# Will this change to a Trainium2 kernel pass its check?

The kernel runs 3 model parts in a row (fastc, vitl, phimoe) on the 8 cores of one Trainium2 chip. It is written with Tile and Bass and kept as a source tree under src/, which a build step joins into one file. The check builds it, runs it in the instruction-level simulator with the race detector on, and compares the outputs with a reference. The source before the change passes.

## The change

~~~diff
--- a/src/common/env.py
+++ b/src/common/env.py
@@ -17,7 +17,7 @@
         self.tc, self.nc, self.ins, self.outs, self.arena = tc, tc.nc, ins, outs, arena
         self.tile, self.bank = arena.tile, arena.bank
         self.semaphores = Semaphores(tc)
-        self.stream = None
+        self.stream, self.center_next = None, 0
         nc = self.nc
         self.zeros, self.spot = arena.tile("zeros"), arena.tile("spot")
         nc.vector.memset(self.spot[:], 0.0)
--- a/src/common/norms.py
+++ b/src/common/norms.py
@@ -3,22 +3,30 @@
     return {"fills" if first else "drains": bank}
 def norm_tasks(sec, env, t, x, ready, banks, eps, write, uses=(), round_x=True, exact=False):
     nc, (_, K, n) = env.nc, x.shape
-    half = n // 2
-    mean, var = sec.bank(banks[0]), sec.bank(banks[1])
-    xb, c, sq, shift, rstd = (t[k] for k in ("xb", "c", "sq", "var", "var" if exact else "rstd"))
-    ident, cost = (env.ident32, 0.5) if exact else (env.ident, 0.15)
+    mean, xb, c = sec.bank(banks[0]), t["xb"], t["c"]
     def product(k):
         return nc.tensor.matmul(mean[:, :n], env.mean[:], (xb if round_x else x)[:, k, :n], start=k == 0, stop=k == K - 1)
-    means, centered, squares, sums = [], [], [], []
+    means, centered = [], []
     for k in range(K):
         copy = ready[k]
         if round_x:
             copy = sec.add("scalar", 0.33, lambda k=k: nc.scalar.activation(xb[:, k, :n], x[:, k], ACT.Copy), [ready[k]], [xb, *uses])
-        means.append(sec.add("tensor", 0.09, lambda k=k: product(k), [copy, *means[-1:]], [xb, env.mean, *uses], **into(mean, k == 0)))
+        tiles = [xb, env.mean, *uses] if round_x else [env.mean, *uses]
+        means.append(sec.add("tensor", 0.09, lambda k=k: product(k), [copy, *means[-1:]], tiles, **into(mean, k == 0)))
     for k in range(K):
         sub = lambda k=k: nc.vector.tensor_tensor(c[:, k, :n], x[:, k], mean[:, :n], ALU.subtract)
         centered.append(sec.add("vector", 0.32, sub, [means[-1], ready[k]], [c, *uses], drains=mean))
-        squares.append(sec.add("scalar", 0.33, lambda k=k: nc.scalar.activation(sq[:, k, :n], c[:, k, :n], ACT.Square), [centered[k]], [c, sq]))
+    return centered_tasks(sec, env, t, c[:, :, :n], centered, banks, eps, write, [c], exact)
+def centered_tasks(sec, env, t, c, ready, banks, eps, write, uses, exact=False):
+    nc, (_, K, n) = env.nc, c.shape
+    half = n // 2
+    wide, var = sec.bank(banks[0]), sec.bank(banks[1])
+    sq, shift, rstd = (t[k] for k in ("sq", "var", "var" if exact else "rstd"))
+    ident, cost = (env.ident32, 0.5) if exact else (env.ident, 0.15)
+    squares, sums = [], []
+    for k in range(K):
+        square = lambda k=k: nc.scalar.activation(sq[:, k, :n], c[:, k, :], ACT.Square)
+        squares.append(sec.add("scalar", 0.33, square, [ready[k]], [*uses, sq]))
     def variance(k):
         for i in range(2):
             part = sq[:, k, i * half : i * half + half]
@@ -31,11 +39,16 @@
     root = sec.add("gpsimd", 0.75, lambda: nc.gpsimd.tensor_tensor(rstd[:half], shift[:half], power, ALU.pow), [shifted], [shift, rstd, env.minus_half])
     def spread():
         for i in range(2):
-            part = mean[:, i * half : i * half + half]
+            part = wide[:, i * half : i * half + half]
             out = nc.tensor.matmul(part, rstd[:half, i : i + 1].to_broadcast([half, P]), ident[:half, :half], start=True, stop=True)
         return out
-    wide = sec.add("tensor", cost, spread, [root], [rstd, ident], fills=mean)
-    return [write(k, c[:, k, :n], mean[:, :n], [wide, centered[k]], [c], mean) for k in range(K)]
+    made = sec.add("tensor", cost, spread, [root], [rstd, ident], fills=wide)
+    return [write(k, c[:, k, :], wide[:, :n], [made, ready[k]], uses, wide) for k in range(K)]
+def plain(sec, env, out, uses):
+    def write(k, c, wide, after, touched, bank):
+        times = lambda: env.nc.vector.tensor_tensor(out[:, k, : c.shape[1]], c, wide, ALU.mult)
+        return sec.add("vector", 0.3, times, after, [*touched, *uses], drains=bank)
+    return write
 def scaled(sec, env, out, n_tile, gain, bias, uses):
     nc = env.nc
     def write(k, c, wide, after, touched, bank):
--- a/src/common/section.py
+++ b/src/common/section.py
@@ -25,8 +25,8 @@
             if t.engine == "tensor":
                 start = t.end - t.cost
                 gap = start - end if end is not None else 0.0
-                if gap > 3 * ZEROS:
-                    for _ in range(min(int((gap - 2 * ZEROS) / ZEROS), 16)):
+                if gap > 0.35:
+                    for _ in range(min(int((gap - 0.2) / ZEROS + 0.5), 16)):
                         out.append(Task("tensor", ZEROS, self._zeros, (), [self.warm, self.env.zeros], 0))
                 end = t.end
             out.append(t)
@@ -44,6 +44,10 @@
         return task
     def run(self):
         order = in_order(self.tasks, self.name)
+        import os
+        if os.environ.get("SHOW") == self.name:
+            for x in order: print("T %7.2f %7.2f %-7s %5d %s" % (x.end - x.cost, x.end, x.engine, x.prio, getattr(x.emit, "__qualname__", "")[:70]))
+        if os.environ.get("SHOW"): print("SECTION", self.name, "%.1f" % max(t.end for t in order), {e: "%.1f" % sum(t.cost for t in order if t.engine == e) for e in ENGINES})
         order = order if self.warm is None else self._fill(order)
         sems, counts, done = self.env.semaphores.next(), dict.fromkeys(ENGINES, 0), {}
         for t in order:
--- /dev/null
+++ b/src/fastc/center.py
@@ -0,0 +1,34 @@
+from src.common.base import ALU, P, X
+from src.fastc import config as c
+BIASES = ("b_o", "b_pw2", "b_f2down")
+def center(sec, env, key, prio, at, sums):
+    nc, w, slot, junk, ends = env.nc, env.stream.take(key), env.stream.slots[key], env.tile("ct_junk"), []
+    means = env.tile("ct_means")
+    first = env.center_next
+    env.center_next += w.shape[1]
+    for k in range(w.shape[1]):
+        mean = means[:, first + k : first + k + 1]
+        to = junk[:, len(sums) % 2, :]
+        add = lambda k=k, mean=mean, to=to: nc.vector.tensor_scalar(to, w[:, k, :], 1.0 / c.D, 0.0, ALU.mult, ALU.add, accum_out=mean)
+        made = sec.add("vector", 0.35, add, sums[-2:-1], [slot, junk, means], prio, at=at)
+        sums.append(made)
+        less = lambda k=k, mean=mean: nc.vector.tensor_scalar_sub(w[:, k, :], w[:, k, :], mean)
+        ends.append(sec.add("vector", 0.25, less, [made], [slot, means], prio + 1))
+    return ends
+def center_biases(sec, env, groups, bank, prio, at):
+    nc, ps, small, sums, out = env.nc, sec.bank(bank), env.tile("ct_b16"), env.tile("ct_sums"), env.tile("ct_bias")
+    tiles = [g.tile for g in groups]
+    copies = [
+        sec.add("vector", 0.1, lambda i=i, g=g: nc.vector.tensor_copy(small[:, i, :], g(BIASES[i])), [], [small, *tiles], prio, at=at) for i, g in enumerate(groups)
+    ]
+    n = len(groups) * c.K
+    product = lambda: nc.tensor.matmul(ps[:, :n], env.mean[:], small[:].rearrange("p i k -> p (i k)"), start=True, stop=True)
+    made = sec.add("tensor", 0.1, product, copies, [small, env.mean], prio, fills=ps)
+    parts = ps[:, :n].rearrange("p (i k) -> p i k", k=c.K)
+    made = sec.add("vector", 0.15, lambda: nc.vector.reduce_sum(sums[:], parts, X), [made], [sums], prio, drains=ps)
+    ends = []
+    for i, g in enumerate(groups):
+        less = lambda i=i, g=g: nc.vector.tensor_scalar_sub(out[:, i, :], g(BIASES[i]), sums[:, i : i + 1])
+        ends.append(sec.add("vector", 0.1, less, [made], [out, sums, *tiles], prio))
+    return ends
+
--- a/src/fastc/conv.py
+++ b/src/fastc/conv.py
@@ -7,10 +7,12 @@
     for i in range(TAPS * c.K):
         put = lambda i=i: nc.gpsimd.tensor_scalar(out[:, i, :], env.ident[:], cols("taps", i), 0.5, ALU.mult, ALU.mult)
         sec.add("gpsimd", 0.35, put, [], [out, env.ident, cols.tile], 800, at=c.WAIT)
-def gated(sec, env, cols, h, ready, mask, banks):
+def halved_bias(sec, env, made):
+    half, bias = env.tile("cv_half"), env.tile("pw1_bias")
+    sec.add("vector", 0.1, lambda: env.nc.vector.tensor_scalar_mul(half[:], bias[:, c.K :], 0.5), [made], [half, bias], 860)
+def gated(sec, env, h, ready, mask, banks):
     nc, w = env.nc, env.stream.take("fastc_pw1")
-    u, halved, gate, value = (env.tile(n) for n in ("cv_u", "cv_half", "cv_gate", "cv_value"))
-    half = sec.add("gpsimd", 0.1, lambda: nc.gpsimd.tensor_scalar_mul(halved[:], cols("b_pw1")[:, c.K :], 0.5), [], [halved, cols.tile])
+    u, bias, halved, gate, value = (env.tile(n) for n in ("cv_u", "pw1_bias", "cv_half", "cv_gate", "cv_value"))
     ring, place, ends = [sec.bank(b) for b in banks], [None, None], []
     for d in range(c.K):
         outs = []
@@ -24,8 +26,8 @@
             if j == 0:
                 act = lambda d=d, ps=ring[i]: nc.scalar.activation(gate[:, d % 2, :], ps[:, : c.WIDE], ACT.Tanh, bias=halved[:, d : d + 1], scale=0.5)
             else:
-                act = lambda d=d, ps=ring[i]: nc.scalar.activation(value[:, d % 2, :], ps[:, : c.WIDE], ACT.Identity, bias=cols("b_pw1", d))
-            outs.append(sec.add("scalar", 0.36, act, [made, half, place[d % 2]], [gate, value, halved, cols.tile], drains=ring[i]))
+                act = lambda d=d, ps=ring[i]: nc.scalar.activation(value[:, d % 2, :], ps[:, : c.WIDE], ACT.Identity, bias=bias[:, d : d + 1])
+            outs.append(sec.add("scalar", 0.36, act, [made, place[d % 2]], [gate, value, halved, bias], drains=ring[i]))
         times = lambda d=d: nc.vector.scalar_tensor_tensor(u[:, d, :], gate[:, d % 2, :], 1.0, value[:, d % 2, :], ALU.add, ALU.mult)
         place[d % 2] = sec.add("vector", 0.3, times, outs, [u, gate, value])
         edge = lambda d=d: nc.vector.tensor_tensor(u[:, d, 132:140], u[:, d, 132:140], mask[:], ALU.mult)
@@ -50,8 +52,8 @@
         silu = lambda: nc.scalar.activation(out[:, k, :n], n_tile[:, k, :n], ACT.Silu, bias=cols("b_dw", k), scale=cols("g_dw", k))
         return sec.add("scalar", 0.36, silu, [first], [n_tile, out, cols.tile])
     return write
-def project_out(sec, env, cols, s, ready, x, out, banks):
-    nc, w, ends = env.nc, env.stream.take("fastc_pw2"), []
+def project_out(sec, env, s, ready, x, out, banks):
+    nc, w, bias, ends = env.nc, env.stream.take("fastc_pw2"), env.tile("ct_bias"), []
     for d in range(c.K):
         ps = sec.bank(banks[d])
         def run(d=d, ps=ps):
@@ -60,8 +62,8 @@
             return last
         made = sec.add("tensor", pe(c.K * c.OWN), run, ready, [s, env.stream.slots["fastc_pw2"]], fills=ps)
         add = lambda d=d, ps=ps: nc.vector.scalar_tensor_tensor(
-            out[:, d, :], ps[:, : c.OWN], cols("b_pw2", d), x[:, d, 4 : 4 + c.OWN], ALU.add, ALU.add
+            out[:, d, :], ps[:, : c.OWN], bias[:, 1, d : d + 1], x[:, d, 4 : 4 + c.OWN], ALU.add, ALU.add
         )
-        ends.append(sec.add("vector", 0.35, add, [made], [out, x, cols.tile], drains=ps))
+        ends.append(sec.add("vector", 0.35, add, [made], [out, x, bias], drains=ps))
     return ends
 
--- a/src/fastc/ffn.py
+++ b/src/fastc/ffn.py
@@ -3,7 +3,7 @@
 from src.common.norms import into
 from src.fastc import config as c
 M = c.FF // P
-def feed_forward(sec, env, cols, which, h, h_ready, base, base_ready, out, banks):
+def feed_forward(sec, env, bias, which, h, h_ready, base, base_ready, out, banks, down_ready=()):
     nc, n, hid, stream = env.nc, out.shape[2], env.tile(f"{which}_hid"), env.stream
     up_banks, down_banks = ([sec.bank(b) for b in ring] for ring in banks)
     active, ends, part = [], [], M // c.UP_LOADS[which]
@@ -15,8 +15,8 @@
                 last = nc.tensor.matmul(ps[:, :n], w[:, k, at : at + P], h[:, k, :n], start=k == 0, stop=k == c.K - 1)
             return last
         made = sec.add("tensor", pe(c.K * n), up, h_ready, [h, stream.slots[key]], fills=up_banks[i])
-        silu = lambda m=m, ps=up_banks[i]: nc.scalar.activation(hid[:, m, :n], ps[:, :n], ACT.Silu, bias=cols(f"b_{which}up", m))
-        active.append(sec.add("scalar", 0.05 + act(n), silu, [made], [hid, cols.tile], drains=up_banks[i]))
+        silu = lambda m=m, ps=up_banks[i]: nc.scalar.activation(hid[:, m, :n], ps[:, :n], ACT.Silu, bias=bias[1][:, m : m + 1])
+        active.append(sec.add("scalar", 0.05 + act(n), silu, [made], [hid, bias[0]], drains=up_banks[i]))
     for d in range(c.K):
         i, made = d % len(down_banks), None
         for g in range(0, M, 4):
@@ -25,7 +25,7 @@
                 for k in range(g, g + 4):
                     last = nc.tensor.matmul(ps[:, :n], w[:, k % 8, d * P : d * P + P], hid[:, k, :n], start=k == 0, stop=k == M - 1)
                 return last
-            made = sec.add("tensor", pe(4 * n), down, [active[g + 3], made], [hid, stream.slots[key]], **into(down_banks[i], g == 0))
+            made = sec.add("tensor", pe(4 * n), down, [active[g + 3], made, *down_ready[g : g + 4]], [hid, stream.slots[key]], **into(down_banks[i], g == 0))
         add = lambda d=d, ps=down_banks[i]: nc.vector.scalar_tensor_tensor(out[:, d, :], ps[:, :n], 0.5, base[:, d, :n], ALU.mult, ALU.add)
         ends.append(sec.add("vector", 0.35, add, [made, base_ready[d]], [out, base], drains=down_banks[i]))
     return ends
--- a/src/fastc/first.py
+++ b/src/fastc/first.py
@@ -5,7 +5,7 @@
 def first_half(env, cols, h, base, raw):
     sec, one, two = env.section("fastc_first", warm=7), cols["f_one"], cols["f_two"]
     x = env.tile("x1")
-    ends = ffn.feed_forward(sec, env, one, "f1", h, [], base, [None] * fc.K, x, ((0, 1, 2), (3, 4)))
+    ends = ffn.feed_forward(sec, env, (one.tile, one("b_f1up")), "f1", h, [], base, [None] * fc.K, x, ((0, 1, 2), (3, 4)))
     out, n, rot = env.tile("qkv_h"), env.tile("ln_n"), env.tile("rot")
     turned = [two.turn_tasks(sec, 6, 4.0), *inputs.table_tasks(sec, env, raw, 6, 10.0), *fh.arrange_weights(sec, env, 12.0)]
     write = scaled(sec, env, out, n, two("g_a"), two("b_a"), [two.tile])
--- /dev/null
+++ b/src/fastc/fold.py
@@ -0,0 +1,28 @@
+from src.common.base import ALU, P
+from src.common.norms import into
+from src.fastc import config as c
+PLAN_OF = {"pw1": ("c", 8), "f2up": ("f2", 16)}
+def fold(sec, env, gains, biases, name, keys, bank, prio, at):
+    nc, ps, norm, blocks = env.nc, sec.bank(bank), PLAN_OF[name][0], PLAN_OF[name][1]
+    small, out, w = env.tile(f"{name}_b16"), env.tile(f"{name}_bias"), [env.stream.take(k) for k in keys]
+    slots, each = [env.stream.slots[k] for k in keys], blocks // len(keys)
+    rounded = sec.add("vector", 0.1, lambda: nc.vector.tensor_copy(small[:], gains(f"b_{norm}")), [], [small, gains.tile], prio)
+    products, done = [], []
+    for i, slot in enumerate(slots):
+        for first in range(0, each, 4):
+            def columns(i=i, first=first):
+                for m in range(first, first + 4):
+                    for k in range(c.K):
+                        to = ps[:, i * each + m : i * each + m + 1]
+                        last = nc.tensor.matmul(to, w[i][:, k, m * P : m * P + P], small[:, k : k + 1], start=k == 0, stop=k == c.K - 1)
+                return last
+            made = sec.add("tensor", 0.45, columns, [rounded, *products[-1:]], [slot, small], prio, at=at, **into(ps, not products))
+            products.append(made)
+        tasks = []
+        for k in range(c.K):
+            scale = lambda i=i, k=k: nc.vector.tensor_scalar_mul(w[i][:, k, :], w[i][:, k, :], gains(f"g_{norm}", k))
+            tasks.append(sec.add("vector", 0.35, scale, [made], [slot, gains.tile], prio + 0.2))
+        done.append(tasks)
+    add = lambda: nc.vector.tensor_tensor(out[:], ps[:, :blocks], biases(f"b_{name}"), ALU.add)
+    return done, sec.add("vector", 0.12, add, products[-1:], [out, biases.tile], prio + 0.1, drains=ps)
+
--- a/src/fastc/mix.py
+++ b/src/fastc/mix.py
@@ -1,10 +1,10 @@
 from src.common.base import ALU, P
 from src.common.costs import pe
 from src.fastc import config as c
-def project_out(sec, env, cols, got, x, out, banks):
+def project_out(sec, env, got, x, out, banks):
     nc, w = env.nc, env.stream.take("fastc_o")
     up = lambda: nc.vector.tensor_copy(got[c.HEAD :, 0::2, :], got[: c.HEAD, 1::2, :])
-    moved, ends = sec.add("vector", 0.6, up, [], [got], at=4.5), []
+    moved, ends, bias = sec.add("vector", 0.4, up, [], [got], at=4.5), [], env.tile("ct_bias")
     for d in range(c.K):
         ps = sec.bank(banks[d])
         def run(d=d, ps=ps):
@@ -12,7 +12,7 @@
                 last = nc.tensor.matmul(ps[:, : c.WIDE], w[:, j, d * P : d * P + P], got[:, 2 * j, :], start=j == 0, stop=j == c.K - 1)
             return last
         made = sec.add("tensor", pe(c.K * c.WIDE), run, [moved], [got, env.stream.slots["fastc_o"]], fills=ps)
-        add = lambda d=d, ps=ps: nc.vector.scalar_tensor_tensor(out[:, d, :], ps[:, : c.WIDE], cols("b_o", d), x[:, d, :], ALU.add, ALU.add)
-        ends.append(sec.add("vector", 0.35, add, [made], [out, x, cols.tile], drains=ps))
+        add = lambda d=d, ps=ps: nc.vector.scalar_tensor_tensor(out[:, d, :], ps[:, : c.WIDE], bias[:, 0, d : d + 1], x[:, d, :], ALU.add, ALU.add)
+        ends.append(sec.add("vector", 0.35, add, [made], [out, x, bias], drains=ps))
     return ends
 
--- a/src/fastc/plan.py
+++ b/src/fastc/plan.py
@@ -22,7 +22,7 @@
     "f1_h": (_COLS, BF16, "start", "f1"),
     "f1_base": (_COLS, F32, "start", "f1"),
     "f1_hid": ((c.FF // 128, c.WIDE), BF16, "f1", "f1"),
-    "x1": (_COLS, F32, "f1", "tail"),
+    "x1": (_COLS, F32, "f1", "f1"),
     "qkv_h": (_COLS, BF16, "f1", "f1"),
     "swap": ((128,), BF16, "start", "f1"),
     "norm_ones": ((c.HEADS, 2 * c.HEADS), BF16, "start", "f1"),
@@ -44,9 +44,19 @@
     "mix_send": ((c.HEADS, c.WIDE), BF16, "att", "e2"),
     "mix_all": ((c.HEADS, c.WIDE), BF16, "e1", "tail"),
     "taps": ((36, 128), BF16, "f1", "tail"),
+    "ct_junk": ((2, c.D), BF16, "att", "tail"),
+    "ct_means": ((24,), F32, "att", "tail"),
+    "ct_b16": ((3, c.K), BF16, "att", "att"),
+    "ct_sums": ((3,), F32, "att", "att"),
+    "ct_bias": ((3, c.K), F32, "att", "tail"),
+    "pw1_b16": ((c.K,), BF16, "att", "tail"),
+    "pw1_bias": ((8,), F32, "att", "tail"),
+    "f2up_b16": ((c.K,), BF16, "tail", "tail"),
+    "f2up_bias": ((16,), F32, "tail", "tail"),
+    "cv_c": (_COLS, F32, "tail", "tail"),
     "x2": (_COLS, F32, "tail", "tail"),
     "cv_h": (_COLS, BF16, "tail", "tail"),
-    "cv_half": ((c.K,), F32, "tail", "tail"),
+    "cv_half": ((c.K,), F32, "att", "tail"),
     "cv_gate": ((2, c.WIDE), F32, "tail", "tail"),
     "cv_value": ((2, c.WIDE), F32, "tail", "tail"),
     "cv_u": (_COLS, BF16, "tail", "tail"),
--- a/src/fastc/tail.py
+++ b/src/fastc/tail.py
@@ -1,43 +1,51 @@
 from concourse import mybir
 from src.common.base import ACT
-from src.common.norms import norm_tasks, norm_tiles, scaled
+from src.common.norms import centered_tasks, norm_tasks, norm_tiles, plain, scaled
 from src.fastc import config as fc
 from src.fastc import conv, ffn, finish, mix
+from src.fastc.center import center
+from src.fastc.fold import fold
 from src.phimoe import keys as pk
 from src.vitl import config as vc
 from src.vitl import fold as vf
-from src.vitl import heads as vh
 def tail(env, cols, got, edge, taps):
-    sec, two, three = env.section("fastc_tail", warm=7), cols["f_two"], cols["f_three"]
-    sec.idle(20, 7)
+    sec, three = env.section("fastc_tail", warm=7), cols["f_three"]
+    sec.idle(18, 7)
     sec.preload(ACT.Silu)
-    vh.prepare(sec, env, 900)
     pk.prepare(sec, env, cols["p_cols"])
-    t, n, x1, x2, x3, x4 = (norm_tiles(env), *(env.tile(k) for k in ("ln_n", "x1", "x2", "x3", "x4")))
-    ends = mix.project_out(sec, env, two, got, x1, x2, (0, 1, 2, 3))
+    t, n, c1, x2, x3, x4 = (norm_tiles(env), *(env.tile(k) for k in ("ln_n", "ln_c", "x2", "x3", "x4")))
+    folded, bias = fold(sec, env, three, three, "f2up", [f"fastc_f2up{i}" for i in range(fc.UP_LOADS["f2"])], 4, 2000, 5.0)
+    sums = []
+    down_ready = [task for i in range(2) for task in center(sec, env, f"fastc_f2down{i}", 3000, 6.0, sums)]
+    ends = mix.project_out(sec, env, got, c1, x2, (0, 1, 2, 3))
     h = env.tile("cv_h")
-    ready = norm_tasks(sec, env, t, x2, ends, (5, 6), fc.EPS, scaled(sec, env, h, n, two("g_c"), two("b_c"), [two.tile]), [x2])
-    vf.fold_biases(sec, env, cols["v_cols"], 6, 20.0)
-    vf.fold_weights(sec, env, cols["v_cols"], 900, 38.0)
-    ready = conv.gated(sec, env, three, h, ready, edge, (0, 1, 2, 3))
+    ready = centered_tasks(sec, env, t, x2[:], ends, (5, 6), fc.EPS, plain(sec, env, h, [h]), [x2])
+    ready = conv.gated(sec, env, h, ready, edge, (0, 1, 2, 3))
     y, ends = conv.convolve(sec, env, taps, ready, (0, 1))
     s = env.tile("cv_s")
-    ready = norm_tasks(sec, env, t, y, ends, (5, 6), fc.EPS, conv.activated(sec, env, three, s, n), [y])
-    ends = conv.project_out(sec, env, three, s, ready, x2, x3, (0, 1, 2, 3))
-    half, base = env.tile("f2_half"), env.tile("f2_base")
-    halved = sec.add("gpsimd", 0.1, lambda: env.nc.gpsimd.tensor_scalar_mul(half[:], three("b_f2down"), 0.5), [], [half, three.tile])
+    ready = norm_tasks(sec, env, {**t, "c": env.tile("cv_c")}, y, ends, (5, 6), fc.EPS, conv.activated(sec, env, three, s, n), [y])
+    ends = conv.project_out(sec, env, s, ready, x2, x3, (0, 1, 2, 3))
+    half, base, centered = env.tile("f2_half"), env.tile("f2_base"), env.tile("ct_bias")
+    halved = sec.add("gpsimd", 0.1, lambda: env.nc.gpsimd.tensor_scalar_mul(half[:], centered[:, 2, :], 0.5), [], [half, centered], -7)
     add = lambda k: env.nc.gpsimd.tensor_scalar_add(base[:, k, :], x3[:, k, :], half[:, k : k + 1])
-    bases = [sec.add("gpsimd", 0.7, lambda k=k: add(k), [ends[k], halved], [base, x3, half]) for k in range(fc.K)]
+    bases = [sec.add("gpsimd", 0.7, lambda k=k: add(k), [ends[k], halved], [base, x3, half], len(sec.tasks) + 60) for k in range(fc.K)]
     h = env.tile("f2_h")
-    ready = norm_tasks(sec, env, t, x3, ends, (5, 6), fc.EPS, scaled(sec, env, h, n, three("g_f2"), three("b_f2"), [three.tile]), [x3])
-    ends = ffn.feed_forward(sec, env, three, "f2", h, ready, base, bases, x4, ((0, 1, 2), (3, 4)))
+    ready = centered_tasks(sec, env, t, x3[:], ends, (5, 6), fc.EPS, plain(sec, env, h, [h]), [x3])
+    up_ready = [*ready, bias, *(task for load in folded for task in load)]
+    up_bias = env.tile("f2up_bias")
+    ends = ffn.feed_forward(sec, env, (up_bias, up_bias), "f2", h, up_ready, base, bases, x4, ((0, 1, 2), (3, 4)), down_ready)
     y0 = env.tile("y0")
-    ready = norm_tasks(sec, env, t, x4, ends, (5, 6), fc.EPS, scaled(sec, env, y0, n, three("g_out"), three("b_out"), [three.tile]), [x4], exact=True)
+    ready = centered_tasks(sec, env, t, x4[:], ends, (5, 6), fc.EPS, scaled(sec, env, y0, n, three("g_out"), three("b_out"), [three.tile]), [x4], exact=True)
     mine = env.tile("n_mine")[:].rearrange("p (k t) -> p k t", k=vc.KY)
     def write(k, c, wide, after, touched, bank):
         times = lambda: env.nc.vector.tensor_tensor(mine[:, k, :], c, wide, mybir.AluOpType.mult)
         return sec.add("vector", 0.3, times, after, [*touched, env.tile("n_mine")], drains=bank)
-    norm_tasks(sec, env, t, y0[:, :, fc.B], ready, (5, 6), vc.EPS, write, [y0], round_x=False)
-    finish.rows(sec, env, y0, ready, (0, 1))
+    norm_tasks(sec, env, {**t, "c": env.tile("cv_c")}, y0[:, :, fc.B], ready, (5, 6), vc.EPS, write, [y0], round_x=False)
+    sec.run()
+def tail_end(env, cols):
+    sec = env.section("fastc_end", warm=7)
+    finish.rows(sec, env, env.tile("y0"), [], (0, 1))
+    vf.fold_weights(sec, env, cols, 900, 0.0)
+    vf.fold_biases(sec, env, cols, 6, 0.0)
     sec.run()
 
--- a/src/phimoe/keys.py
+++ b/src/phimoe/keys.py
@@ -16,7 +16,7 @@
         sec.add("vector" if i % 2 else "scalar", 0.9, take, [made], [out], prio, drains=ps)
 def prepare(sec, env, cols):
     nc, sin, one = env.nc, env.tile("ph_sin"), env.tile("ph_ones")
-    add = lambda run, tile: sec.add("gpsimd", 0.1, run, [], [tile, cols.tile], 950, at=34.0)
+    add = lambda run, tile: sec.add("gpsimd", 0.1, run, [], [tile, cols.tile], 950, at=20.0)
     add(lambda: nc.gpsimd.tensor_copy(sin[:64], cols("sin")[:64]), sin)
     add(lambda: nc.gpsimd.tensor_scalar_mul(sin[64:], cols("sin")[64:], -1.0), sin)
     add(lambda: nc.gpsimd.memset(one[:], 1.0), one)
--- a/src/schedule.py
+++ b/src/schedule.py
@@ -8,8 +8,10 @@
 from src.fastc import config as fc
 from src.fastc import conv, finish, gather, inputs, start
 from src.fastc import heads as fh
+from src.fastc.center import center, center_biases
 from src.fastc.first import first_half
-from src.fastc.tail import tail
+from src.fastc.fold import fold
+from src.fastc.tail import tail, tail_end
 from src.phimoe import attention as pa
 from src.phimoe import config as pc
 from src.phimoe import heads as ph
@@ -18,6 +20,7 @@
 from src.phimoe import tokens as pt
 from src.program import vectors
 from src.vitl import attention as va
+from src.vitl import heads as vh
 from src.vitl import output as vo
 from src.vitl.rest import second_layer_rest
 STAGES = ("start", "f1", "e1", "att", "e2", "tail", "e3", "vatt", "e4", "vout", "ptok", "patt", "pout")
@@ -63,7 +66,13 @@
             for i, name in enumerate(("f_three", "v_cols", "p_cols")):
                 cols[name].turn(i)
             def background(sec):
-                conv.tap_weights(sec, env, cols["f_three"], taps)
+                two, three, sums = cols["f_two"], cols["f_three"], []
+                center_biases(sec, env, (two, three, three), 7, 800, 8.0)
+                center(sec, env, "fastc_o", 810, 11.0, sums)
+                conv.tap_weights(sec, env, three, taps)
+                _, bias = fold(sec, env, two, three, "pw1", ["fastc_pw1"], 7, 850, 14.5)
+                conv.halved_bias(sec, env, bias)
+                center(sec, env, "fastc_pw2", 870, 16.5, sums)
             fa.attend(env, q, k, values, cols["f_two"], background)
             bound.redo(env, "f_at", lambda: fa.attend(env, q, k, values, cols["f_two"]))
             x.send()()
@@ -72,8 +81,10 @@
         n_all, n_mine = env.tile("n_all"), env.tile("n_mine")
         with exchange(env, ("repeat", [(n_all[:], n_mine[:], "R p f -> S p R f")])) as x:
             tail(env, cols, mix_all, env.tile("edge"), taps)
+            landed = x.send()
+            tail_end(env, cols["v_cols"])
             stream.ahead("vitl_up7")
-            x.send()()
+            landed()
         marker = mark(env, n_all)
         stream.ahead("phimoe_q1", marker)
         base = env.tile("v_base")
@@ -84,7 +95,10 @@
         y0 = nc.dram_tensor("y0_all", [fc.T, fc.D], send.dtype)
         with exchange(env, ("repeat", finish.moves(env, y0)), ("rearrange", [(got[:], send[:].rearrange("p (s t) -> p s t", s=8), "R p S f -> S p R f")])) as x:
             stored = x.send(0)
-            va.attend(env, n_all, lambda sec: pk.keys(sec, env, (4, 5), -20))
+            def ahead(sec):
+                pk.keys(sec, env, (4, 5), -20)
+                return vh.prepare(sec, env, -20)
+            va.attend(env, n_all, ahead)
             bound.redo(env, "v_at", lambda: va.attend(env, n_all))
             landed = x.send(1)
             stored()
--- a/src/vitl/attention.py
+++ b/src/vitl/attention.py
@@ -10,7 +10,7 @@
     bounded = ahead is not None
     nc, sec = env.nc, env.section("vitl_attention" if bounded else "vitl_attention_again")
     if bounded:
-        ahead(sec)
+        zeros, ones = ahead(sec)
         sec.idle(22, 7)
         sec.preload(ACT.Exp)
     rows, send, bias = env.tile("v_rows"), env.tile("vmix_send"), env.tile("b_folded")
@@ -29,13 +29,13 @@
         pieces = [[(_span(k, 4 * i, 4), 512 * i) for i in range(2)]]
         at.append(Head(q, k, env.tile(f"vv{h}"), c.ONES[h], lambda x, i: _span(x, i, 1), _span, pieces, [] if bounded else made, h))
         if bounded:
-            at[h].late = lambda end, r, h=h: [parts["q", (end - 1) // 4][0], parts["k", (r - 1) // 4][h]]
+            at[h].late = lambda end, r, h=h: [zeros[h], parts["q", (end - 1) // 4][0], parts["k", (r - 1) // 4][h]]
     steps = [(chunk, h) for chunk in chunks for h in range(2)]
     ready = att.largest(at[0], *chunks[0], 0)
     values = heads.project_values(sec, env, n, (5, 7), 1.4)
     last = values[1][-1]
     for h in range(2):
-        at[h].values = lambda r: [last]
+        at[h].values = lambda r, h=h: [last, ones[h]] if bounded else [last]
     for i, ((first, count), h) in enumerate(steps):
         after = att.largest(at[steps[i + 1][1]], *steps[i + 1][0], i + 1) if i + 1 < len(steps) else None
         def even_out(sums, inv, tasks, bank, i=i, h=h, count=count):
--- a/src/vitl/heads.py
+++ b/src/vitl/heads.py
@@ -8,10 +8,10 @@
         tasks += [fill(q, q[c.HEAD - h * c.HEAD : 2 * c.HEAD - h * c.HEAD, :], 0.0), fill(k, k[c.ONES[h] : c.ONES[h] + 1, :], 1.0)]
     return tasks
 def prepare(sec, env, prio):
-    for h in range(2):
-        k, v = (env.tile(f"v{t}{h}") for t in "kv")
-        for tile, part, value in ((k, k[c.HEAD - h * c.HEAD : 2 * c.HEAD - h * c.HEAD, :], 0.0), (v, v[:, :, c.HEAD :], 1.0)):
-            sec.add("gpsimd", 0.9, lambda part=part, value=value: env.nc.gpsimd.memset(part, value), [], [tile], prio)
+    fill = lambda tile, part, value: sec.add("gpsimd", 0.9, lambda: env.nc.gpsimd.memset(part, value), [], [tile], prio)
+    keys, values = ([env.tile(f"v{t}{h}") for h in range(2)] for t in "kv")
+    zeros = [fill(k, k[c.HEAD - h * c.HEAD : 2 * c.HEAD - h * c.HEAD, :], 0.0) for h, k in enumerate(keys)]
+    return zeros, [fill(v, v[:, :, c.HEAD :], 1.0) for v in values]
 def project(sec, env, n, banks, prio):
     nc = env.nc
     bias, done = env.tile("b_folded"), []
~~~

## Review

The diff adds tasks with priorities, tiles lists and at values through sec.add in src/common/section.py, and its hunks touch _fill and run. How does add turn the tiles list, drains and fills into dependencies, and how does run order and signal the tasks?

~~~text
$ cat -n src/common/section.py | sed -n '1,80p'
1	from src.common.tasks import ENGINES, Task, in_order
2	ZEROS = 0.22
3	class Section:
4	    def __init__(self, env, name, warm=None):
5	        self.env, self.name, self.tasks, self.banks, self.users = env, name, [], {}, {}
6	        self.warm = None if warm is None else self.bank(warm)
7	    def bank(self, first, width=512):
8	        if first not in self.banks:
9	            self.banks[first] = self.env.bank(first, [width])
10	        return self.banks[first]
11	    def _zeros(self, bank=None):
12	        zeros, out = self.env.zeros, self.warm if bank is None else bank
13	        return self.env.nc.tensor.matmul(out[:, :512], zeros[:, :128], zeros[:], start=True, stop=True)
14	    def idle(self, count, bank, width=512):
15	        for _ in range(count):
16	            self.zeros_task(self.bank(bank, width), -9)
17	    def preload(self, func):
18	        spot = self.env.spot
19	        self.add("scalar", 1.3, lambda: self.env.nc.scalar.activation(spot[:1], spot[:1], func), [], [spot], -9)
20	    def zeros_task(self, bank, prio, at=0.0):
21	        self.add("tensor", ZEROS, lambda: self._zeros(bank), [], [self.env.zeros], prio, fills=bank, at=at)
22	    def _fill(self, order):
23	        out, end = [], None
24	        for t in order:
25	            if t.engine == "tensor":
26	                start = t.end - t.cost
27	                gap = start - end if end is not None else 0.0
28	                if gap > 3 * ZEROS:
29	                    for _ in range(min(int((gap - 2 * ZEROS) / ZEROS), 16)):
30	                        out.append(Task("tensor", ZEROS, self._zeros, (), [self.warm, self.env.zeros], 0))
31	                end = t.end
32	            out.append(t)
33	        return out
34	    def add(self, engine, cost, emit, after=(), uses=(), prio=None, fills=None, drains=None, at=0.0):
35	        drains = [] if drains is None else drains if isinstance(drains, list) else [drains]
36	        banks = [*drains, *([] if fills is None else [fills])]
37	        if fills is not None:
38	            users = self.users.setdefault(id(fills), [])
39	            after, users[:] = [*after, *users], []
40	        task = Task(engine, cost, emit, after, [*uses, *banks], len(self.tasks) if prio is None else prio, at)
41	        for bank in banks:
42	            self.users.setdefault(id(bank), []).append(task)
43	        self.tasks.append(task)
44	        return task
45	    def run(self):
46	        order = in_order(self.tasks, self.name)
47	        order = order if self.warm is None else self._fill(order)
48	        sems, counts, done = self.env.semaphores.next(), dict.fromkeys(ENGINES, 0), {}
49	        for t in order:
50	            counts[t.engine] += 1
51	            t.count = counts[t.engine]
52	            for tile in t.uses:
53	                done.setdefault(id(tile), (tile, {}))[1][t.engine] = t.count
54	        keys = {(sems[e], n): [] for e, n in counts.items() if n}
55	        for tile, last in done.values():
56	            for e, n in last.items():
57	                keys.setdefault((sems[e], n), []).append(tile)
58	        engine = lambda e: getattr(self.env.nc, e)
59	        with self.env.tc.tile_critical(name=self.name, done=keys):
60	            seen = {e: dict.fromkeys(ENGINES, 0) for e in ENGINES}
61	            for t in order:
62	                need = {}
63	                if t.engine == "gpsimd" and t.count > 1:
64	                    need["gpsimd"] = t.count - 1
65	                for d in t.after:
66	                    if d.engine != "tensor" or t.engine != "tensor":
67	                        need[d.engine] = max(need.get(d.engine, 0), d.count)
68	                for e, n in need.items():
69	                    if seen[t.engine][e] < n:
70	                        engine(t.engine).wait_ge(sems[e], n)
71	                        seen[t.engine][e] = n
72	                t.emit().then_inc(sems[t.engine], 1)
~~~

The answer: dependencies come from after and from bank users, while the uses list feeds the done table of a section. Hazards named: key fills moved into vitl attention, ln_c kept until the tail, bank 7 filled by idle products, semaphores reused by the extra fastc_end section, rewritten stream slots. The vitl heads hunk rewrites prepare, and the tail and schedule hunks move its call: what else writes its key and value rows?

~~~text
$ cat -n src/vitl/heads.py | sed -n '1,60p'
1	from src.common.base import ACT, P
2	from src.vitl import config as c
3	def add_rows(sec, env):
4	    fill = lambda tile, part, value: sec.add("gpsimd", 0.9, lambda: env.nc.gpsimd.memset(part, value), [], [tile], -9)
5	    tasks = []
6	    for h in range(2):
7	        q, k = env.tile(f"vq{h}"), env.tile(f"vk{h}")
8	        tasks += [fill(q, q[c.HEAD - h * c.HEAD : 2 * c.HEAD - h * c.HEAD, :], 0.0), fill(k, k[c.ONES[h] : c.ONES[h] + 1, :], 1.0)]
9	    return tasks
10	def prepare(sec, env, prio):
11	    for h in range(2):
12	        k, v = (env.tile(f"v{t}{h}") for t in "kv")
13	        for tile, part, value in ((k, k[c.HEAD - h * c.HEAD : 2 * c.HEAD - h * c.HEAD, :], 0.0), (v, v[:, :, c.HEAD :], 1.0)):
14	            sec.add("gpsimd", 0.9, lambda part=part, value=value: env.nc.gpsimd.memset(part, value), [], [tile], prio)
15	def project(sec, env, n, banks, prio):
16	    nc = env.nc
17	    bias, done = env.tile("b_folded"), []
18	    for job, (i, t, j) in enumerate((i, t, j) for i, t in ((1, "k"), (0, "q")) for j in range(2)):
19	        ps = sec.bank(banks[job % len(banks)])
20	        made = _product(sec, env, n, i, j, ps, prio)
21	        for h in range(2):
22	            half, tile = slice(h * c.HEAD, h * c.HEAD + c.HEAD), env.tile(f"v{t}{h}")
23	            done.append(_take(sec, env, tile, half, i, j, ps, [made], prio, "vector" if h else "scalar"))
24	    return done
25	def project_squared(sec, env, n, banks, squares, prio):
26	    nc, bias, squared, made = env.nc, env.tile("b_folded"), {}, {}
27	    pieces = [(1, "k", 0), (1, "k", 1), (0, "q", 0), (0, "q", 1)]
28	    for (i, t, j), b in zip(pieces, banks):
29	        ps, piece = sec.bank(b), 2 * i + j
30	        product = _product(sec, env, n, i, j, ps, prio)
31	        square = lambda i=i, piece=piece, ps=ps: nc.scalar.activation(squares[:, piece, :], ps[:], ACT.Square, bias=bias[:, i : i + 1])
32	        squared[piece] = sec.add("scalar", 0.6, square, [product], [squares, bias], prio - 0.5, drains=ps)
33	    for (i, t, j), b in zip(pieces, banks):
34	        ps, after, every = sec.bank(b), [squared[2 * i + j]], slice(0, P)
35	        if t == "q":
36	            made[t, j] = [_take(sec, env, env.tile("vq0"), every, i, j, ps, after, prio, "vector")]
37	            continue
38	        halves = [slice(h * c.HEAD, h * c.HEAD + c.HEAD) for h in range(2)]
39	        after_all = [*after, squared[1]] if j else after
40	        made[t, j] = [_take(sec, env, env.tile("vk0"), halves[0], i, j, ps, after_all, prio, "scalar")]
41	        made[t, j].append(_take(sec, env, env.tile("vk1"), halves[1], i, j, ps, after, prio, "vector"))
42	    return made, squared
43	def _product(sec, env, n, i, j, ps, prio):
44	    nc, folded = env.nc, env.tile("w_folded")
45	    n4 = n.rearrange("p r (k t) -> p r k t", k=c.KY)
46	    def run():
47	        out = ps[:].rearrange("p (a b) -> p a b", a=4)
48	        for k in range(c.KY):
49	            last = nc.tensor.matmul(out, folded[:, k, i * P : i * P + P], n4[:, 4 * j : 4 * j + 4, k, :], start=k == 0, stop=k == c.KY - 1)
50	        return last
51	    return sec.add("tensor", 0.9, run, [], [n, folded], prio, fills=ps, at=c.WAIT)
52	def _take(sec, env, tile, part, i, j, ps, after, prio, engine):
53	    nc, bias = env.nc, env.tile("b_folded")
54	    out, src, shift = tile[part, j * 512 : j * 512 + 512], ps[part, :], bias[part, i : i + 1]
55	    if engine == "vector":
56	        return sec.add(engine, 0.75, lambda: nc.vector.tensor_scalar_add(out, src, shift), after, [tile, bias], prio, drains=ps)
57	    return sec.add(engine, 0.65, lambda: nc.scalar.activation(out, src, ACT.Identity, bias=shift), after, [tile, bias], prio, drains=ps)
58	def project_values(sec, env, n, banks, prio):
59	    nc = env.nc
60	    folded = env.tile("w_folded")
~~~

The tail hunk reads ln_c, and the plan hunk changes the stages of x1 and cv_half and adds the ct tiles. What stages does the plan in src/fastc/plan.py give to ln_c and its neighbours?

~~~text
$ cat -n src/fastc/plan.py | sed -n '1,80p'
1	from src.common.base import BF16, F32
2	from src.common import attention, bound
3	from src.fastc import config as c
4	_COLS = (c.K, c.WIDE)
5	PLAN = {
6	    "x_rows": ((2, c.D), BF16, "start", "start"),
7	    "x_normed": ((2, c.D), BF16, "start", "start"),
8	    "x_stats": ((2, 6), F32, "start", "start"),
9	    "x_aggr": ((2, 2), F32, "start", "start"),
10	    "x_root": ((2,), F32, "start", "start"),
11	    "rot_raw": ((2, 2, 32), BF16, "start", "f1"),
12	    "rot_wide": ((2, 2, 128), BF16, "start", "f1"),
13	    "rot": ((2, c.OWN), BF16, "start", "f1"),
14	    "edge": ((8,), F32, "start", "tail"),
15	    "ln_xb": (_COLS, BF16, "f1", "tail"),
16	    "ln_c": (_COLS, F32, "f1", "tail"),
17	    "ln_sq": (_COLS, BF16, "f1", "tail"),
18	    "ln_n": (_COLS, BF16, "f1", "tail"),
19	    "ln_var": ((2,), F32, "f1", "tail"),
20	    "ln_rstd": ((2,), BF16, "f1", "tail"),
21	    "f1_half": ((c.K,), F32, "start", "f1"),
22	    "f1_h": (_COLS, BF16, "start", "f1"),
23	    "f1_base": (_COLS, F32, "start", "f1"),
24	    "f1_hid": ((c.FF // 128, c.WIDE), BF16, "f1", "f1"),
25	    "x1": (_COLS, F32, "f1", "tail"),
26	    "qkv_h": (_COLS, BF16, "f1", "f1"),
27	    "swap": ((128,), BF16, "start", "f1"),
28	    "norm_ones": ((c.HEADS, 2 * c.HEADS), BF16, "start", "f1"),
29	    "w_heads": ((c.K, c.HEADS, 128), BF16, "f1", "f1"),
30	    "qk_plain": ((c.RING, c.OWN), BF16, "f1", "f1"),
31	    "qk_part": ((2, c.RING, c.OWN), F32, "f1", "f1"),
32	    "qk_square": ((c.RING, c.OWN), BF16, "f1", "f1"),
33	    "qk_send": ((c.HEADS, c.OWN), BF16, "f1", "e1"),
34	    "vb_send": ((c.HEADS, c.HEAD), BF16, "f1", "e1"),
35	    "va_send": ((c.HEADS, c.HEAD + 2), BF16, "f1", "e1"),
36	    "norm_best": ((1,), F32, "f1", "f1"),
37	    "q_all": ((c.GATHERED,), BF16, "start", "att"),
38	    "k_all": ((c.GATHERED,), BF16, "start", "att"),
39	    "va_all": ((c.HEADS, c.HEAD + 2), BF16, "start", "att"),
40	    "v_tiles": ((c.T // 128, c.HEAD + 1), BF16, "start", "att"),
41	    **attention.plan("f_at", "att"),
42	    **bound.plan("f_at", "att"),
43	    "mix_rows": ((2, 4, c.HEAD), BF16, "att", "att"),
44	    "mix_send": ((c.HEADS, c.WIDE), BF16, "att", "e2"),
45	    "mix_all": ((c.HEADS, c.WIDE), BF16, "e1", "tail"),
46	    "taps": ((36, 128), BF16, "f1", "tail"),
47	    "x2": (_COLS, F32, "tail", "tail"),
48	    "cv_h": (_COLS, BF16, "tail", "tail"),
49	    "cv_half": ((c.K,), F32, "tail", "tail"),
50	    "cv_gate": ((2, c.WIDE), F32, "tail", "tail"),
51	    "cv_value": ((2, c.WIDE), F32, "tail", "tail"),
52	    "cv_u": (_COLS, BF16, "tail", "tail"),
53	    "cv_y": ((c.K, c.OWN), F32, "tail", "tail"),
54	    "cv_s": ((c.K, c.OWN), BF16, "tail", "tail"),
55	    "x3": ((c.K, c.OWN), F32, "tail", "tail"),
56	    "f2_half": ((c.K,), F32, "tail", "tail"),
57	    "f2_h": (_COLS, BF16, "tail", "tail"),
58	    "f2_base": ((c.K, c.OWN), F32, "tail", "tail"),
59	    "f2_hid": ((c.FF // 128, c.OWN), BF16, "tail", "tail"),
60	    "x4": ((c.K, c.OWN), F32, "tail", "tail"),
61	    "y0": ((c.K, c.OWN), BF16, "tail", "tail"),
62	    "y0_b": ((c.D,), BF16, "tail", "vout"),
63	    "y0_a": ((c.D,), BF16, "tail", "vatt"),
64	}
~~~

The plan places ln_c from f1 to tail, so its span is not cut. In vitl/heads.py add_rows line 8 writes one row of vk inside the half that prepare zeroes at lines 12 to 14. With the call of prepare moved by the tail and schedule hunks, which tasks of the vitl attention section touch vk and the value tiles, and with what after lists?

~~~text
$ cat -n src/vitl/attention.py | sed -n '1,75p'
1	from src.common.attention import Attention, Head
2	from src.common.bound import hint, of_squares
3	from src.common.base import ACT, ALU, P
4	from src.vitl import config as c
5	from src.vitl import heads
6	CHUNKS = [(0, 2), (2, 3), (5, 3)]
7	def _span(t, i, n):
8	    return t[:, i * P : (i + n) * P]
9	def attend(env, n, ahead=None):
10	    bounded = ahead is not None
11	    nc, sec = env.nc, env.section("vitl_attention" if bounded else "vitl_attention_again")
12	    if bounded:
13	        ahead(sec)
14	        sec.idle(22, 7)
15	        sec.preload(ACT.Exp)
16	    rows, send, bias = env.tile("v_rows"), env.tile("vmix_send"), env.tile("b_folded")
17	    if bounded:
18	        squares = env.tile("v_at_p")
19	        parts, squared = heads.project_squared(sec, env, n, (4, 5, 6, 7), squares, -2.0)
20	        bound = of_squares(sec, env, "v_at", squares, squared, c.SCALE, 4, -1.5)
21	    else:
22	        rows_added, bound = heads.add_rows(sec, env), None
23	        made = [*heads.project(sec, env, n, (4, 5, 6, 7), -2.0), *rows_added]
24	    att = Attention(sec, env, "v_at", c.T // P, c.SCALE, bound)
25	    chunks = [(0, 4), (4, 4)] if bounded else CHUNKS
26	    at = []
27	    for h in range(2):
28	        q, k = env.tile("vq0" if bounded else f"vq{h}"), env.tile(f"vk{h}")
29	        pieces = [[(_span(k, 4 * i, 4), 512 * i) for i in range(2)]]
30	        at.append(Head(q, k, env.tile(f"vv{h}"), c.ONES[h], lambda x, i: _span(x, i, 1), _span, pieces, [] if bounded else made, h))
31	        if bounded:
32	            at[h].late = lambda end, r, h=h: [parts["q", (end - 1) // 4][0], parts["k", (r - 1) // 4][h]]
33	    steps = [(chunk, h) for chunk in chunks for h in range(2)]
34	    ready = att.largest(at[0], *chunks[0], 0)
35	    values = heads.project_values(sec, env, n, (5, 7), 1.4)
36	    last = values[1][-1]
37	    for h in range(2):
38	        at[h].values = lambda r: [last]
39	    for i, ((first, count), h) in enumerate(steps):
40	        after = att.largest(at[steps[i + 1][1]], *steps[i + 1][0], i + 1) if i + 1 < len(steps) else None
41	        def even_out(sums, inv, tasks, bank, i=i, h=h, count=count):
42	            wide = inv[:, :count].unsqueeze(2).to_broadcast([P, count, c.HEAD])
43	            even = lambda: nc.vector.tensor_tensor(rows[:, i // 2 % 2, :count, h, :], sums[:, :, : c.HEAD], wide, ALU.mult)
44	            return sec.add("vector", 0.08 + count / 15, even, tasks, [rows, att.t["inv"]], att.clock, drains=bank)
45	        even = att.weighted(at[h], first, count, ready, even_out)
46	        if h == 1:
47	            out = send[:, first * P : (first + count) * P]
48	            def place(ps, tasks, out=out):
49	                return sec.add("vector", 0.3 + count / 16, lambda: nc.vector.tensor_scalar_add(out, ps, bias[:, 2:3]), tasks, [send, bias], att.clock, drains=att.line)
50	            att.turn(lambda r, i=i: rows[:, i // 2 % 2, r].rearrange("p h e -> p (h e)"), count, [even], P, place)
51	        ready = after
52	    if bounded:
53	        hint(env, "v_at")
54	    sec.run()
55	    return send
~~~

The fills of prepare get priority -20 in the bounded section, those of add_rows -9 in the repeat section; each section is ordered by in_order, imported at line 1 of section.py. How does it choose the next task, and does priority or start time decide?

~~~text
$ cat -n src/common/tasks.py | sed -n '1,60p'
1	LATENCY = 0.07
2	ENGINES = ("tensor", "scalar", "vector", "gpsimd")
3	class Task:
4	    def __init__(self, engine, cost, emit, after, uses, prio, at=0.0):
5	        self.engine, self.cost, self.emit, self.uses, self.prio, self.at = engine, cost, emit, uses, prio, at
6	        self.after = [t for t in after if t is not None]
7	        self.end = self.count = None
8	def _reach(task, engine):
9	    return task.end + (0.0 if task.engine == engine == "tensor" else LATENCY)
10	def in_order(tasks, name):
11	    left = {e: [t for t in tasks if t.engine == e] for e in ENGINES}
12	    free, out = dict.fromkeys(ENGINES, 0.0), []
13	    while any(left.values()):
14	        best = None
15	        for e, waiting in left.items():
16	            known = [(i, t) for i, t in enumerate(waiting) if all(d.end is not None for d in t.after)]
17	            ready = [(max([free[e], t.at, *(_reach(d, e) for d in t.after)]), t.prio, i) for i, t in known]
18	            if ready:
19	                start = min(r[0] for r in ready)
20	                _, prio, i = min((r for r in ready if r[0] <= max(start, free[e]) + 1e-9), key=lambda r: r[1])
21	                if best is None or (start, prio) < best[:2]:
22	                    best = (start, prio, e, i)
23	        assert best, f"{name}: tasks wait for each other"
24	        start, _, e, i = best
25	        t = left[e].pop(i)
26	        t.end = free[e] = start + t.cost
27	        out.append(t)
28	    return out
~~~

The earlier lines leave the weight slots open: center and fold in the diff call env.stream.take on keys taken a second time in the tail. Where are take, ahead and slots defined and used?

~~~text
$ grep -rnE 'stream\.|def (take|ahead|_?load|next)|class (Stream|Semaphores)|Semaphores\(|\.slots' src
src/vitl/mix.py:8:                w = env.stream.take(f"vitl_o{r // 4}")
src/vitl/mix.py:11:        made = sec.add("tensor", 2.1, run, [], [got, *(env.stream.slots[f"vitl_o{r}"] for r in range(2))], fills=ps)
src/vitl/config.py:11:def loads(ins):
src/vitl/mlp.py:40:        def products(ps=ring[b], w=stream.take(key)):
src/vitl/mlp.py:45:        made = sec.add("tensor", 2.1, products, ready, [h, stream.slots[key]], fills=ring[b])
src/vitl/mlp.py:58:            def products(g=g, ps=ps, part=part, w=stream.take(key)):
src/vitl/mlp.py:62:            made = sec.add("tensor", 1.05, products, [made], [hid[g // 4], stream.slots[key]], **into(ps, g == 0))
src/vitl/rest.py:17:    env.stream.ahead("phimoe_o0")
src/vitl/rest.py:22:    env.stream.ahead("phimoe_o1")
src/vitl/fold.py:4:    nc, w, slot = env.nc, env.stream.take("vitl_qkv"), env.stream.slots["vitl_qkv"]
src/vitl/fold.py:12:    nc, w, slot = env.nc, env.stream.take("vitl_qkv"), env.stream.slots["vitl_qkv"]
src/schedule.py:27:    env.stream.ahead("fastc_f1up0")
src/schedule.py:29:    env.stream.ahead("fastc_f1down1")
src/schedule.py:32:    env.stream.ahead("fastc_v")
src/schedule.py:60:        stream.ahead("fastc_f2down1", marker)
src/schedule.py:71:        stream.ahead("vitl_up1", marker)
src/schedule.py:75:            stream.ahead("vitl_up7")
src/schedule.py:78:        stream.ahead("phimoe_q1", marker)
src/common/semaphores.py:2:class Semaphores:
src/common/semaphores.py:6:    def next(self):
src/common/stream.py:4:class Stream:
src/common/stream.py:6:        self.env, self.loads, self.order, self.tiles, self.slots = env, dict(loads), [k for k, _ in loads], {}, {}
src/common/stream.py:10:    def ahead(self, key, behind=None, queue=None):
src/common/stream.py:15:    def _load(self, key, i, behind, queue):
src/common/stream.py:30:        self.tiles[key], self.slots[key] = view, slot
src/common/stream.py:31:    def take(self, key):
src/common/bound.py:10:def load(env, queue):
src/common/columns.py:16:    def load(self, queue):
src/common/env.py:19:        self.semaphores = Semaphores(tc)
src/phimoe/tokens.py:5:def load_gain(env, queue):
src/phimoe/config.py:9:def loads(ins):
src/phimoe/output.py:10:            w = env.stream.take(f"phimoe_o{g // 2}")
src/phimoe/attention.py:5:def load_mask(env, queue):
src/phimoe/attention.py:36:    nc, past, out = env.nc, env.stream.take("phimoe_v_past"), env.tile("ph_mix")
src/phimoe/heads.py:9:    wq = [env.stream.take(f"phimoe_q{i}") for i in range(2)]
src/phimoe/heads.py:10:    wkv = env.stream.take("phimoe_kv")
src/phimoe/keys.py:4:    nc, past, out = env.nc, env.stream.take("phimoe_k_past"), env.tile("ph_keys")
src/phimoe/keys.py:13:        made = sec.add("tensor", 0.6, turn, [], [env.stream.slots["phimoe_k_past"], env.ident], prio, fills=ps)
src/build.py:158:def load(name):
src/program.py:13:def loads(ins):
(57 lines in all)
~~~

The grep points to src/common/stream.py. In vitl attention add_rows runs in the repeat branch, while the bounded branch gets zeros and ones in late and values, so the row conflict at the key tiles does not arise there. What happens when a key of the stream is taken twice?

~~~text
$ cat -n src/common/stream.py | sed -n '1,50p'
1	from concourse import mybir
2	from src.common.base import P
3	SLOT, SLOTS, LATE = 4096, 13, 5
4	class Stream:
5	    def __init__(self, env, loads, late):
6	        self.env, self.loads, self.order, self.tiles, self.slots = env, dict(loads), [k for k, _ in loads], {}, {}
7	        early = [k for k in self.order if k not in late]
8	        self.place = {k: i % SLOTS for i, k in enumerate(early)} | {k: SLOTS + i for i, k in enumerate(late)}
9	        self.sems = [env.tc.alloc_semaphore(f"slot{i}") for i in range(SLOTS + LATE)]
10	    def ahead(self, key, behind=None, queue=None):
11	        while key not in self.tiles:
12	            name = self.order[len(self.tiles)]
13	            self._load(name, self.place[name], behind, queue or self.env.nc.sync)
14	            behind = None
15	    def _load(self, key, i, behind, queue):
16	        env, (shape, pieces) = self.env, self.loads[key]
17	        size = 1
18	        for n in shape[1:]:
19	            size *= n
20	        assert size <= SLOT, (key, shape)
21	        slot = env.arena.tile("ring", i) if i < SLOTS else env.arena.tile("late_ring", i - SLOTS)
22	        names = "abcd"[: len(shape) - 1]
23	        view = slot[: shape[0], :size].rearrange(f"p ({' '.join(names)}) -> p {' '.join(names)}", **dict(zip(names, shape[1:])))
24	        with env.tc.tile_critical(name="load_" + key, done={(self.sems[i], 16 * len(pieces)): [slot[:]]}) as section:
25	            for index, src in pieces:
26	                queue.dma_start(view[index], src).then_inc(self.sems[i], 16)
27	        if behind is not None:
28	            wait = mybir.DependencyInfo(mybir.DependencyClass.Sync, mybir.DependencyReason.DATA)
29	            env.tc.add_manual_dep(section, behind.ins.name, wait, reason="loads wait for the exchange")
30	        self.tiles[key], self.slots[key] = view, slot
31	    def take(self, key):
32	        return self.tiles[key]
33	def rows_of(w, first, count, lo=0, hi=None):
34	    return w[first * P : (first + count) * P, lo : w.shape[1] if hi is None else hi].rearrange("(k p) n -> p k n", p=P)
35	ALL = (slice(None),)
~~~

The stream grep also named src/common/semaphores.py line 6 for next, and the diff adds one section named fastc_end. How many semaphore sets exist, and are they cleared or given out again between sections?

~~~text
$ cat -n src/common/semaphores.py | sed -n '1,40p'
1	from src.common.tasks import ENGINES
2	class Semaphores:
3	    def __init__(self, tc):
4	        self.sets = [{e: tc.alloc_semaphore(f"{e}_tasks{i}") for e in ENGINES} for i in range(2)]
5	        self.turn = 0
6	    def next(self):
7	        self.turn += 1
8	        return self.sets[self.turn % 2]
~~~

The stream hazard needs the load order around the takes, and the grep showed src/schedule.py lines 27 to 78 for ahead. Which loads stand between the f1, att, tail and vatt sections?

~~~text
$ cat -n src/schedule.py | sed -n '24,103p'
24	ORDERED = {mybir.EngineType.PE, mybir.EngineType.Activation, mybir.EngineType.DVE, mybir.EngineType.Pool}
25	def begin(env, cols):
26	    nc, sync = env.nc, env.nc.sync
27	    env.stream.ahead("fastc_f1up0")
28	    rows, pid = inputs.load_tokens(env, sync, nc.scalar)
29	    env.stream.ahead("fastc_f1down1")
30	    raw = inputs.load_tables(env, sync, pid)
31	    cols["f_two"].load(sync)
32	    env.stream.ahead("fastc_v")
33	    cols["f_one"].load(nc.gpsimd)
34	    for name in ("f_three", "v_cols", "p_cols"):
35	        cols[name].load(sync)
36	    for name in ("vitl_b_o", "vitl_b_down"):
37	        spread(env, name, sync)
38	    pa.load_mask(env, sync)
39	    bound.load(env, sync)
40	    pt.load_gain(env, sync)
41	    zeros, bank = env.zeros, env.bank(7, [512])
42	    def warm(count):
43	        for _ in range(count):
44	            nc.tensor.matmul(bank[:], zeros[:, :128], zeros[:], start=True, stop=True)
45	    h, base = start.first_norm(env, cols["f_one"], rows, (1, 2), warm)
46	    fh.constants(env)
47	    gather.load_ones(env, nc.gpsimd)
48	    nc.gpsimd.memset(env.tile("rot")[:], 0.0)
49	    return h, base, raw, gather.prepare(env)
50	def run(env):
51	    nc, stream = env.nc, env.stream
52	    cols = {name: Columns(env, name, specs) for name, specs, _ in vectors(env.ins)}
53	    with env.tc.manual_schedule(engines=ORDERED):
54	        h, base, raw, (q, k, values) = begin(env, cols)
55	        moves = gather.moves(env, q, k, values)
56	        with exchange(env, ("rearrange", moves)) as x:
57	            first_half(env, cols, h, base, raw)
58	            x.send()()
59	        marker = mark(env, q)
60	        stream.ahead("fastc_f2down1", marker)
61	        mix_send, mix_all, taps = env.tile("mix_send"), env.tile("mix_all"), env.tile("taps")
62	        with exchange(env, ("rearrange", [(mix_all[: fc.HEAD], mix_send[: fc.HEAD], "R p S f -> S p R f")])) as x:
63	            for i, name in enumerate(("f_three", "v_cols", "p_cols")):
64	                cols[name].turn(i)
65	            def background(sec):
66	                conv.tap_weights(sec, env, cols["f_three"], taps)
67	            fa.attend(env, q, k, values, cols["f_two"], background)
68	            bound.redo(env, "f_at", lambda: fa.attend(env, q, k, values, cols["f_two"]))
69	            x.send()()
70	        marker = mark(env, mix_all)
71	        stream.ahead("vitl_up1", marker)
72	        n_all, n_mine = env.tile("n_all"), env.tile("n_mine")
73	        with exchange(env, ("repeat", [(n_all[:], n_mine[:], "R p f -> S p R f")])) as x:
74	            tail(env, cols, mix_all, env.tile("edge"), taps)
75	            stream.ahead("vitl_up7")
76	            x.send()()
77	        marker = mark(env, n_all)
78	        stream.ahead("phimoe_q1", marker)
79	        base = env.tile("v_base")
80	        for i in range(2):
81	            part = slice(512 * i, 512 * i + 512)
82	            nc.gpsimd.tensor_tensor(base[:, part], env.tile("y0_b")[:], env.tile("vitl_b_o")[:, part], mybir.AluOpType.add)
83	        got, send = env.tile("vmix_all"), env.tile("vmix_send")
84	        y0 = nc.dram_tensor("y0_all", [fc.T, fc.D], send.dtype)
85	        with exchange(env, ("repeat", finish.moves(env, y0)), ("rearrange", [(got[:], send[:].rearrange("p (s t) -> p s t", s=8), "R p S f -> S p R f")])) as x:
86	            stored = x.send(0)
87	            va.attend(env, n_all, lambda sec: pk.keys(sec, env, (4, 5), -20))
88	            bound.redo(env, "v_at", lambda: va.attend(env, n_all))
89	            landed = x.send(1)
90	            stored()
91	            landed()
92	        marker = mark(env, got)
93	        token_moves = [(env.tile("ph_got")[:], env.tile("ph_send")[:].rearrange("p s k b -> p s (k b)"), "R p S f -> S p R f")]
94	        with exchange(env, ("rearrange", token_moves), ("repeat", vo.moves(env, 0)), ("repeat", vo.moves(env, 1))) as x:
95	            second_layer_rest(env, cols, got)
96	            behind(env, nc.sync.dma_start(env.outs[0][:, :], y0[:, :], max_dma_last_dim=4096), marker, "the store would hold up the mix")
97	            first_stored = x.send(1)
98	            pt.tokens(env, [env.tile(f"y1_{i}")[:] for i in range(2)], (0,))
99	            landed = x.send(0)
100	            pt.keep_busy(env, 7, 16)
101	            first_stored()
102	            landed(hold=True)
103	            x.send(2)()
~~~

The schedule loads fastc_f2down1 before att, take gives the same view twice, and two semaphore sets alternate in next. In the diff background puts center_biases and fold on bank 7. Which sections and helpers open or fill that bank, through which bank objects and widths?

~~~text
$ grep -rnE '(\.bank\(|warm=|warm\b.*7|_fill|background|lambda sec)' src
src/vitl/mix.py:5:        ps, cols = sec.bank(banks[i]), slice(512 * i, 512 * i + 512)
src/vitl/mlp.py:17:        ps, part = sec.bank(banks[i]).bitcast(BF16), slice(512 * i, 512 * i + 512)
src/vitl/mlp.py:24:        turned = sec.add("tensor", 0.35, turn, [made], [n, env.ident], fills=sec.bank(banks[i]))
src/vitl/mlp.py:31:            out.append(sec.add("scalar" if i else "vector", 0.35 if i else 0.25, take, [turned], [h, cols.tile], drains=sec.bank(banks[i])))
src/vitl/mlp.py:37:    ring = [sec.bank(b) for b in banks]
src/vitl/mlp.py:55:        ps, part, made = sec.bank(banks[half]), slice(512 * half, 512 * half + 512), None
src/vitl/rest.py:7:    sec, third, nc = env.section("vitl_up", warm=7), cols["v_cols"], env.nc
src/vitl/fold.py:13:    b, bias, ps = env.tile("b_a16"), env.tile("b_folded"), sec.bank(bank)
src/vitl/heads.py:19:        ps = sec.bank(banks[job % len(banks)])
src/vitl/heads.py:29:        ps, piece = sec.bank(b), 2 * i + j
src/vitl/heads.py:34:        ps, after, every = sec.bank(b), [squared[2 * i + j]], slice(0, P)
src/vitl/heads.py:64:        ps = sec.bank(banks[j])
src/schedule.py:41:    zeros, bank = env.zeros, env.bank(7, [512])
src/schedule.py:65:            def background(sec):
src/schedule.py:67:            fa.attend(env, q, k, values, cols["f_two"], background)
src/schedule.py:87:            va.attend(env, n_all, lambda sec: pk.keys(sec, env, (4, 5), -20))
src/common/section.py:4:    def __init__(self, env, name, warm=None):
src/common/section.py:6:        self.warm = None if warm is None else self.bank(warm)
src/common/section.py:9:            self.banks[first] = self.env.bank(first, [width])
src/common/section.py:16:            self.zeros_task(self.bank(bank, width), -9)
src/common/section.py:22:    def _fill(self, order):
src/common/section.py:47:        order = order if self.warm is None else self._fill(order)
src/common/bound.py:28:    nc, ps, best = env.nc, sec.bank(bank), env.tile(f"{name}_norm")
src/common/bound.py:38:    nc, ps, norm, select, ones = env.nc, sec.bank(bank), env.tile(f"{name}_norm"), env.tile("pair_sum"), env.tile("half_ones")
src/common/columns.py:24:        nc, rows, ps = self.env.nc, self.rows, sec.bank(bank)
src/common/columns.py:31:        ps = self.env.bank(bank, [P], BF16)
src/common/env.py:31:    def section(self, name, warm=None):
src/common/attention.py:20:        self.wide = [sec.bank(b, 1024) for b in WIDE] if bound is None else []
src/common/attention.py:22:        self.scores = [sec.bank(b) for b in SCORES] if bound is None else [sec.bank(b, 1024) for b in WIDE]
src/common/attention.py:23:        self.sum_banks, self.line = [sec.bank(b) for b in sums], sec.bank(line)
src/common/norms.py:7:    mean, var = sec.bank(banks[0]), sec.bank(banks[1])
src/phimoe/tokens.py:12:    ps = env.bank(banks[0], [c.KY, P], BF16)
src/phimoe/tokens.py:22:    ps = env.bank(bank, [512])
src/phimoe/output.py:7:    ps = env.bank(bank, [BLOCKS, c.HALF])
src/phimoe/output.py:18:    ps = env.bank(bank, [8, c.N], x.dtype)
src/phimoe/output.py:36:            ps = env.bank(banks[2 * i + j], [512], y.dtype)[: c.N]
src/phimoe/attention.py:11:    ps = env.bank(banks[0], [2, ROWS])
src/phimoe/attention.py:17:    s = env.bank(banks[1], [c.CACHE + 1])[:ROWS]
src/phimoe/attention.py:28:    turned = env.bank(banks[2], [3, ROWS], BF16)
src/phimoe/attention.py:37:    ps = env.bank(bank, [ROWS])
(57 lines in all)
~~~

Semaphores.next hands out two sets by turn, and the added fastc_end section shifts every later turn by one. Where does the Tile library handle the done argument of tile_critical and clear or reuse its semaphores?

~~~text
$ grep -rnE 'def tile_critical|done_sem|sem_clear|clear_sem|done=|done:' lib/concourse
(library or docs, not printed)
~~~

The bank grep shows bank objects with widths 512 and 1024 in common/attention.py lines 20 to 23; the lib grep gives tile_critical without clearing details, so that hazard stays open. How does fastc attention open its section, pass its banks and call background from the schedule hunk?

~~~text
$ cat -n src/fastc/attention.py | sed -n '1,70p'
1	from src.common.attention import Attention, Head
2	from src.common.bound import hint, of_norms
3	from src.common.base import ACT, ALU, P
4	from src.fastc import config as c
5	from src.fastc.place import place
6	CHUNKS = [(0, 2), (2, 3), (5, 3), (8, 2)]
7	def _tile(t, i):
8	    start = i * c.OWN if i < 8 else 8 * c.OWN + (i - 8) * P
9	    return t[:, start : start + P]
10	def _span(t, i, n):
11	    if i >= 8:
12	        return t[:, 8 * c.OWN + (i - 8) * P : 8 * c.OWN + (i - 8 + n) * P]
13	    return t[:, : 8 * c.OWN].rearrange("p (r f) -> p r f", r=8)[:, i : i + n, c.B]
14	def _gathered(sec, env, q, k, values, head):
15	    nc, apart = env.nc, env.tile("va_all")
16	    gaps = lambda x: x[: c.HEAD, : 8 * c.OWN].rearrange("p (r f) -> p r f", r=8)[:, :, c.A]
17	    flat = lambda x: x[: c.HEAD, 8 * c.OWN :].rearrange("p (r f) -> p r f", r=8)
18	    close = [sec.add("vector", 0.25, lambda x=x: nc.vector.tensor_copy(flat(x), gaps(x)), [], [x], -3, at=c.WAIT) for x in (q, k)]
19	    moved = []
20	    for i in range(4):
21	        to, src = values[32 * i : 32 * i + 32, 8:, : c.HEAD], apart[:32, i::4, : c.HEAD]
22	        moved.append(sec.add("gpsimd", 0.3, lambda to=to, src=src: nc.gpsimd.tensor_copy(to, src), [], [values, apart], -3, at=c.WAIT))
23	    head.at = c.WAIT
24	    head.late = lambda end, r: close if max(end, r) > 8 else []
25	    head.values = lambda r: moved if r > 8 else []
26	def attend(env, q, k, values, cols, background=None):
27	    bounded = background is not None
28	    nc, sec = env.nc, env.section("fastc_attention" if bounded else "fastc_attention_again")
29	    rows, send = env.tile("mix_rows"), env.tile("mix_send")
30	    pieces = [[(_span(k, 4 * i, 4), 0), (_tile(k, 8 + i), 512)] for i in range(2)]
31	    head, bound = Head(q, k, values, c.HEAD, _tile, _span, pieces), None
32	    if bounded:
33	        sec.idle(24, 7)
34	        sec.preload(ACT.Exp)
35	        _gathered(sec, env, q, k, values, head)
36	        bound = of_norms(sec, env, "f_at", env.tile("va_all"), c.HEAD, c.SCALE, 7, -4, c.WAIT)
37	    att = Attention(sec, env, "f_at", c.T // P, c.SCALE, bound)
38	    chunks = [(0, 4), (4, 4), (8, 2)] if bounded else CHUNKS
39	    ready = att.largest(head, *chunks[0], 0)
40	    for j, (first, n) in enumerate(chunks):
41	        after = att.largest(head, *chunks[j + 1], j + 1) if j + 1 < len(chunks) else None
42	        def scale(sums, inv, after, bank, j=j, n=n):
43	            wide = inv[:, :n].unsqueeze(2).to_broadcast([P, n, c.HEAD])
44	            even = lambda: nc.vector.tensor_tensor(rows[:, j % 2, :n, :], sums[:, :, : c.HEAD], wide, ALU.mult)
45	            return sec.add("vector", 0.08 + n / 15, even, after, [rows, att.t["inv"]], att.clock, drains=bank)
46	        even = att.weighted(head, first, n, ready, scale)
47	        put = lambda ps, last, first=first, n=n: place(sec, env, send, ps, first, n, last, att, cols)
48	        att.turn(lambda i, j=j: rows[:, j % 2, i, :], n, [even], c.HEAD, put)
49	        ready = after
50	    if bounded:
51	        background(sec)
52	        hint(env, "f_at")
53	    sec.run()
54	    return send
~~~

The last lines show that fastc attention opens its section without warm and adds background after its own tasks, so _fill is not called there; sec.idle(24, 7) at line 33 does add idle products on bank 7, and fills orders that bank if the object is shared. Open remain the bank numbers of common attention, the clearing of semaphores in the library and the SBUF placement. What does the check print for the changed kernel?

## Verdict

1. The change centres and folds weights in place in their slots, keeps ln_c from f1 for the tail, ends x1 at f1, moves the key and value fills into vitl attention, and adds the section fastc_end.
2. Slots: stream.py 31-32 returns the same view at each take. center subtracts from a block k after the sums of that block. fold scales after the last product of its slot. up_ready and down_ready order the readers in the tail. Across sections, uses feed the done table (section.py 52-57).
3. ct_junk alternates by len(sums), and sums[-2:-1] names the earlier writer of the same half.
4. ln_c is planned f1 to tail (plan.py 16). The later norm_tasks calls in the tail get cv_c, so they do not write c1.
5. Bank 7: fastc attention has no warm bank (attention.py 28), so _fill adds nothing, and section.py 37-39 makes a fill wait for earlier users of that bank object. In the tail fold uses bank 4, and its users precede the down products.
6. Keys and values: late and values now carry zeros and ones. add_rows runs in the repeat branch (vitl attention.py 21-23).
7. in_order emits a topological order, so section waits form no cycle.
8. Open: two semaphore sets alternate (semaphores.py 4-8) and fastc_end shifts their turns; the clearing was not read. SBUF placement, the bank numbers of common attention, and bf16 rounding of the rewritten weights are open too. The semaphore turn weighs most, and likely the library orders it.

Forecast: passes.

## The check

~~~text
tile_stack_fastc_vitl_phimoe.py: 49 modules, 1890 lines
Relative error of output 0 in the simulator: 4.649e-03
Relative error of output 1 in the simulator: 5.400e-03
Relative error of output 2 in the simulator: 6.205e-03
1 passed
~~~

## What the pass rests on

The check printed 1 passed with relative errors up to 6.205e-03. The central new risk is fold, whose vector scaling overwrites weight slots that the tensor products read; section.py takes waits from after. With made replaced by rounded and the products' own at kept, does the race detector report the slot?

In src/fastc/fold.py the scale tasks on vector wait for made, the last product of their slot on tensor. That wait alone is named for the overwrite of weights that the products still read to form the bias. With rounded instead, scale waits for the vector copy of the small bias, and at=at keeps it near the products in time. Tensor reads and vector writes of the same slot should then run with nothing ordering them, unless other waits of the section happen to do so.

~~~diff
--- a/src/fastc/fold.py
+++ b/src/fastc/fold.py
@@ -21,7 +21,7 @@
         tasks = []
         for k in range(c.K):
             scale = lambda i=i, k=k: nc.vector.tensor_scalar_mul(w[i][:, k, :], w[i][:, k, :], gains(f"g_{norm}", k))
-            tasks.append(sec.add("vector", 0.35, scale, [made], [slot, gains.tile], prio + 0.2))
+            tasks.append(sec.add("vector", 0.35, scale, [rounded], [slot, gains.tile], prio + 0.2, at=at))
         done.append(tasks)
     add = lambda: nc.vector.tensor_tensor(out[:], ps[:, :blocks], biases(f"b_{name}"), ALU.add)
     return done, sec.add("vector", 0.12, add, products[-1:], [out, biases.tile], prio + 0.1, drains=ps)
~~~

Data race: the race detector likely reports a RaceCondition between a vector tensor_scalar write and a tensor matmul read of a weight slot, in fastc_attention or in fastc_tail.

~~~text
tile_stack_fastc_vitl_phimoe.py: 49 modules, 1890 lines
E   concourse.bass_interp.WorkerRaceCondition: Worker process crashed during simulation: 1 (exit code 1), 2 (exit code 1), 3 (exit code 1), 4 (exit code 1), 5 (exit code 1), 6 (exit code 1), 7 (exit code 1), 8 (exit code 1)
E   Worker 1 raised bass_rust.RaceCondition: Single-core race (core 0)
E   READ(ring9_900) without proper synchronization with prior op WRITE(ring9_900) which is DVE instruction #112, but this READ is only synchronized with DVE instructions through #111.
E   Prior Instruction I-1176 : DVE TensorScalarPtr wait:S[slot9]>=16 out=[dt.bfloat16@ring9_900_set:[[4096, 128], [1, 1024]]] in=[dt.bfloat16@ring9_900_set:[[4096, 128], [1, 1024]], dt.float32@f_two_115_set+12:[[29, 128], [1, 1]]] op0=AluOpType.mult reverse0=False op1=AluOpType.bypass reverse1=False apply_transpose=False is_tensor_scalar_addr=False is_scalar_tensor_tensor=False is_tensor_tensor_scan=False negate_second_output=False  update:S[vector_tasks0]++1 layer=timed_kernel
E   Current Instruction I-1224 :  PE Matmult wait:S[slot9]>=16 out=[dt.float32@bank7_945_set:[[512, 128], [1, 1]]] in=[dt.bfloat16@pw1_b16_963_set:[[4, 128], [1, 1]], dt.bfloat16@ring9_900_set:[[4096, 128], [1, 128]]] start_tensor_calc=True stop_tensor_calc=False tile_size=(128, 128) tile_position=(0, 0)  layer=timed_kernel
E   Prior WRITE AP: PhysicalAccessPattern(ap=[[4096, 128], [1, 1024]], offset=0, dtype=dt.bfloat16, dynamic_ap_info=None, memref='ring9_900', memsetref='ring9_900_set', shape_register=None, bass_ap=None)
E   Current READ AP: PhysicalAccessPattern(ap=[[4096, 128], [1, 128]], offset=0, dtype=dt.bfloat16, dynamic_ap_info=None, memref='ring9_900', memsetref='ring9_900_set', shape_register=None, bass_ap=None)
E   Shadow view of prior WRITE:755
E   Shadow view of current READ:790
E   Prior Instruction Traceback:
E     File "test_sim_stack_fastc_vitl_phimoe.py", line 1161, in test_tile_stack_fastc_vitl_phimoe
E       _rtest()
E     File "test_sim_stack_fastc_vitl_phimoe.py", line 867, in test_tile_stack_fastc_vitl_phimoe
E       _ret = tile_stack_fastc_vitl_phimoe_kernel(tc, ins, outs)
E     File "src/main.py:23, in tile_stack_fastc_vitl_phimoe_kernel
E       schedule__run(env)
E     File "src/schedule.py:76, in schedule__run
E       fastc_attention__attend(env, q, k, values, cols["f_two"], background)
E     File "src/fastc/attention.py:53, in fastc_attention__attend
E       sec.run()
E     File "src/common/section.py:76, in run
E       t.emit().then_inc(sems[t.engine], 1)
E     File "src/fastc/fold.py:23, in <lambda>
E       scale = lambda i=i, k=k: nc.vector.tensor_scalar_mul(w[i][:, k, :], w[i][:, k, :], gains(f"g_{norm}", k))
E   Current Instruction Traceback:
E     File "test_sim_stack_fastc_vitl_phimoe.py", line 1161, in test_tile_stack_fastc_vitl_phimoe
E       _rtest()
E     File "test_sim_stack_fastc_vitl_phimoe.py", line 867, in test_tile_stack_fastc_vitl_phimoe
E       _ret = tile_stack_fastc_vitl_phimoe_kernel(tc, ins, outs)
E     File "src/main.py:23, in tile_stack_fastc_vitl_phimoe_kernel
E       schedule__run(env)
E     File "src/schedule.py:76, in schedule__run
E       fastc_attention__attend(env, q, k, values, cols["f_two"], background)
E     File "src/fastc/attention.py:53, in fastc_attention__attend
E       sec.run()
E     File "src/common/section.py:76, in run
E       t.emit().then_inc(sems[t.engine], 1)
E     File "src/fastc/fold.py:17, in columns
E       last = nc.tensor.matmul(to, w[i][:, k, m * common_base__P : m * common_base__P + common_base__P], small[:, k : k + 1], start=k == 0, stop=k == fastc_config__K - 1)
E   caused by RuntimeError: in instruction I-1224: OpDebugInfo(OpDebugInfoData { op_name: None, tensorizer_id: None, filename: Some("tile_stack_fastc_vitl_phimoe.py"), lineno: Some(698), bass_funcname: Some("fastc_fold__fold.<locals>.columns"), kernel_name: Some("test_tile_stack_fastc_vitl_phimoe:timed_kernel"), 
E   (The other workers' errors are in this exception's `raised`, and on stderr.)
1 failed
~~~

## Why

In src/fastc/fold.py the tensor products read a weight slot to form the bias, and the vector scale tasks overwrite that slot in place. Each scale task lists made, the last product of its slot, in after, from which src/common/section.py takes its waits. The changed kernel passed. With made replaced by rounded and at=at added, the race detector raised RaceCondition in fastc attention: a matmul read of ring9_900 was synchronized with DVE instructions only through #111, while the scaling write was #112. That patch changed the dependency and the start time together. The runs do not isolate the semaphore turns, the SBUF placement or the moved key fills. In these runs, fold's overwrite held when it waited for the last product of its slot, and failed when it waited for the bias copy instead, with at=at added.

Read before the verdict: src/common/section.py:1-80, src/vitl/heads.py:1-60, src/fastc/plan.py:1-80, src/vitl/attention.py:1-75, src/common/tasks.py:1-60, src/common/stream.py:1-50, src/common/semaphores.py:1-40, src/schedule.py:24-103, src/fastc/attention.py:1-70.
